# Will this change to a Trainium2 kernel pass its check?

The kernel runs 3 model parts in a row (gemma270, modernb, openelm) on the 8 cores of one Trainium2 chip. It is written with Tile and Bass and kept as a source tree under src/, which a build step joins into one file. The check builds it, runs it in the instruction-level simulator with the race detector on, and compares the outputs with a reference. The source before the change passes.

## The change

~~~diff
--- a/src/common/stream.py
+++ b/src/common/stream.py
@@ -1,8 +1,8 @@
 from src.common.arena import BF16
-RING, PIECE, WINDOW = 8, 2560, 6
+RING, PIECE, WINDOW = 10, 2560, 6
 class Load:
     def __init__(self, tensor, dst, src, span):
-        self.tensor, self.dst, self.src, self.span = tensor, dst, src, span
+        self.tensor, self.dst, self.src, self.span, self.sem = tensor, dst, src, span, None
         count, parts = dst.shape[1:3]
         size = (span.stop - span.start) // count
         step, cut = max(1, PIECE // size), -(-size // PIECE)
@@ -10,7 +10,7 @@
         self.pieces = [(slice(i, min(i + step, count)), part) for i in range(0, count, step) for part in cuts]
 class Stream:
     def __init__(self, k):
-        self.k, self.shelf, self.loads, self.sent, self.piece, self.live = k, k.arena.shelf["ring"], [], 0, 0, {}
+        self.k, self.shelf, self.loads, self.sent, self.turn, self.live = k, k.arena.shelf["ring"], [], 0, 0, {}
         self.sems = [k.tc.alloc_semaphore(f"stream{i}") for i in range(RING)]
     def plan(self, name, shape, src, rows=slice(None), view=None):
         size = 2
@@ -35,26 +35,29 @@
                 break
             self.sent += 1
         return out
-    def send(self, most=None, after=(), pieces=None):
+    def next(self):
+        self.turn += 1
+        return self.sems[self.turn % RING]
+    def send(self, most=None, after=(), pieces=None, window=WINDOW):
         nc, table, under_way = self.k.nc, {}, []
         todo = self.ready(most, pieces)
         if not todo:
             return
-        with self.k.tc.tile_critical(name=f"stream{self.piece}", done=table):
+        with self.k.tc.tile_critical(name=f"stream{self.turn}", done=table):
             if after:
                 nc.sync.clobber_nop([nc.sync.lower_ap(t[:]) for t in after])
+            last = {}
             for load, piece in todo:
-                if len(under_way) >= WINDOW:
-                    nc.sync.wait_ge(*under_way[-WINDOW])
-                sem = self.sems[self.piece % RING]
+                if len(under_way) >= window:
+                    nc.sync.wait_ge(*under_way[-window])
+                sem = load.sem = load.sem or self.next()
                 under_way.append((sem, 16 * sum(sem is other for other, _ in under_way) + 16))
                 nc.sync.dma_start(load.dst[:, *piece], load.src[:, *piece]).then_inc(sem, 16)
-                table[under_way[-1]] = [load.tensor[:]]
-                self.piece += 1
-            table[under_way[0]].extend(t[:] for t in after)
+                last[load] = under_way[-1]
+            table |= {point: [load.tensor[:]] for load, point in last.items()}
+            table[last[todo[0][0]]].extend(t[:] for t in after)
     def hold(self, *tensors):
-        sem, nc = self.sems[self.piece % RING], self.k.nc
-        self.piece += 1
+        sem, nc = self.next(), self.k.nc
         with self.k.tc.tile_critical(name="hold", done={(sem, 1): [t[:] for t in tensors]}):
             nc.sync.keepalive_nop([nc.sync.lower_ap(t[:]) for t in tensors]).then_inc(sem, 1)
     def end(self):
--- a/src/gemma/kv.py
+++ b/src/gemma/kv.py
@@ -5,35 +5,26 @@
 from src.gemma.config import CH, EPS, HALVES, KV
 ACT = mybir.ActivationFunctionType
 ALU = mybir.AluOpType
-def project(k, l, t, w):
+def make(k, l, t, w):
     nc, n, pl = k.nc, t.n, k.g
-    bk, bv = (k.arena.bank[i] for i in KV[t.g][:2])
-    with Section(k, f"g{l}_kv_{t.g.name}") as s:
-        pk, pv = wide(bk, [HALVES, n]), wide(bv, [256])[:n]
+    bk, bv, bs = (k.arena.bank[i] for i in KV[t.g])
+    pk, pv, total = wide(bk, [HALVES, n]), wide(bv, [256])[:n], wide(bs, [n])
+    with Section(k, "kv") as s:
         for e in range(HALVES):
             for ch in range(CH):
-                mm = nc.tensor.matmul(pk[:, e, :], w.k[:, ch, 128 * e : 128 * e + 128], t.h[:, ch, :], start=ch == 0, stop=ch == CH - 1)
-        s.wait(nc.scalar, s.pe(mm))
+                nc.tensor.matmul(pk[:, e, :], w.k[:, ch, 128 * e : 128 * e + 128], t.h[:, ch, :], start=ch == 0, stop=ch == CH - 1)
+        nc.scalar.activation(t.ksq[:], pk, ACT.Square)
         for ch in range(CH):
-            mm = nc.tensor.matmul(pv, t.h[:, ch, :], w.v[:, ch, :], start=ch == 0, stop=ch == CH - 1)
-        valued = s.pe(mm)
-        s.act(nc.scalar.activation(t.ksq[:], pk, ACT.Square))
+            if ch == 3:
+                summed = norms.sums(k, s, total, t.ksq)
+            nc.tensor.matmul(pv, t.h[:, ch, :], w.v[:, ch, :], start=ch == 0, stop=ch == CH - 1)
         for e in range(HALVES):
-            s.act(nc.scalar.activation(t.kg[:, e, :], pk[:, e, :], ACT.Copy, scale=pl.knorm.cols[:, e, l : l + 1]))
-        s.wait(nc.scalar, valued)
-        s.act(nc.scalar.activation(t.vs[:], pv, ACT.Copy))
-        s.ends(pe=[w.k, w.v, t.h, bk, bv], act=[bk, bv, t.ksq, t.kg, t.vs, pl.knorm.cols])
-def turn(k, l, t):
-    nc, n, c, bank = k.nc, t.n, k.c, k.arena.bank[KV[t.g][2]]
-    with Section(k, f"g{l}_kturn_{t.g.name}") as s:
-        total = wide(bank, [n])
-        rooted = norms.root(k, s, t.rk[:], total, c.eps(256, EPS), norms.sums(k, s, total, t.ksq))
-        s.dve(nc.vector.tensor_tensor(t.kt[:], t.kg[:], t.cos[:].unsqueeze(1).broadcast_to([128, HALVES, n]), ALU.mult))
+            nc.scalar.activation(t.kg[:, e, :], pk[:, e, :], ACT.Copy, scale=pl.knorm.cols[:, e, l : l + 1])
+        norms.root(k, s, t.rk[:], total, k.c.eps(256, EPS), summed)
+        nc.scalar.activation(t.vs[:], pv, ACT.Copy)
+        nc.vector.tensor_tensor(t.kt[:], t.kg[:], t.cos[:].unsqueeze(1).broadcast_to([128, HALVES, n]), ALU.mult)
         for e in range(HALVES):
-            turned = s.dve(nc.vector.tensor_tensor(t.ku[:, e, :], t.kg[:, 1 - e, :], t.sin[:, e, :], ALU.mult))
-        s.wait(nc.vector, turned)
-        turned = s.dve(nc.vector.tensor_tensor(t.kt[:], t.kt[:], t.ku[:], ALU.add))
-        s.wait(nc.vector, turned, rooted)
-        s.dve(nc.vector.tensor_tensor(t.ks[:], t.kt[:], t.rk[:].unsqueeze(1).broadcast_to([128, HALVES, n]), ALU.mult))
-        s.ends(pe=[t.ksq, c.ones, bank], act=[bank, t.rk, c.epsilon], dve=[t.kg, t.kt, t.ku, t.cos, t.sin, t.rk, t.ks])
+            nc.vector.tensor_tensor(t.ku[:, e, :], t.kg[:, 1 - e, :], t.sin[:, e, :], ALU.mult)
+        nc.vector.tensor_tensor(t.kt[:], t.kt[:], t.ku[:], ALU.add)
+        nc.vector.tensor_tensor(t.ks[:], t.kt[:], t.rk[:].unsqueeze(1).broadcast_to([128, HALVES, n]), ALU.mult)
 
--- a/src/gemma/order.py
+++ b/src/gemma/order.py
@@ -37,10 +37,9 @@
     a, b = (pl.tok[g] for g in GROUPS)
     if l == 0:
         with Flow(k, "g0_keys"):
-            kv.project(k, l, a, w)
             load.angles(k, a)
+            kv.make(k, l, a, w)
             load.enter(k, b)
-            kv.turn(k, l, a)
         send(k, l, a)
         load.mask(k)
     with Flow(k, f"g{l}_ask"):
@@ -48,10 +47,10 @@
         norm.root(k, b, ((ENTER[B][2], 0), DOWN[B][2])[l])
         norm.pre(k, b)
         query.project(k, l, a, w)
-        kv.project(k, l, b, w)
+        list(query.turn(k, a))
         if l == 0:
             load.angles(k, b)
-        kv.turn(k, l, b)
+        kv.make(k, l, b, w)
     send(k, l, b)
     k.stream.send(after=[b.ks, b.vs])
     if l == 1:
@@ -60,15 +59,14 @@
         query.project(k, l, b, w)
         attend(k, l, a, b, w)
         gated(k, l, a, b, w)
-    k.stream.free(w.k, w.v, w.q, w.o, *w.gate, *w.up)
-    k.stream.send((2, 4)[l])
+        down(k, l, a, b, w)
+    k.stream.free(w.k, w.v, w.q, w.o, *w.gate, *w.up, w.down)
     if l == 0:
+        k.stream.send(2, window=4)
         ahead.loads(k)
-    with Flow(k, f"g{l}_down"):
-        down(k, l, a, b, w)
-    k.stream.free(w.down)
-    if l == 0:
         send(k, 1, a)
+    else:
+        k.stream.send(4, window=4)
 def gated(k, l, a, b, w):
     nc, pl = k.nc, k.g
     norm.weigh(k, b, OUT[B][0], pl.norm[2 + l])
@@ -102,15 +100,16 @@
     else:
         hand.pick(k, a, 8, 32)
     proj.down(k, l, b, w, range(2, 5))
+    norm.weigh(k, b, DOWN[B][0], pl.norm[6 + l])
     if l == 0:
         norm.root(k, a, DOWN[A][2])
         norm.pre(k, a)
-    norm.weigh(k, b, DOWN[B][0], pl.norm[6 + l])
     norm.root(k, b, DOWN[B][1])
     if l == 0:
+        beat(k, 3, 2, 4)
         norm.post(k, b)
-        kv.project(k, 1, a, k.gw[1])
-        kv.turn(k, 1, a)
+        kv.make(k, 1, a, k.gw[1])
+        beat(k, 3, 4, 4)
     else:
         hand.pick_ahead(k, b, 40, 32)
         hand.hand(k, (5, 6))
@@ -127,13 +126,15 @@
     query.roots(k, l, a)
     score[0](), score[1]()
     query.roots(k, l, b)
-    score[4](A)
     top[0](), soft[0](), top[1](), soft[1]()
-    beat(k, 4, 4, 4)
+    asked = query.turn(k, b)
+    next(asked)
+    beat(k, 4, 5, 4)
     scale[0](), turn[0]()
-    beat(k, 4, 2, 4)
+    next(asked)
     scale[1](), turn[1]()
-    score[3](A), mix[0](), keep[0](), mix[1](), keep[1]()
+    next(asked)
+    score[4](A), mix[0](), keep[0](), score[3](A), mix[1](), keep[1]()
     score[4](B), score[3](B)
     top[4](), soft[4](), top[3](), soft[3]()
     if l:
--- a/src/gemma/query.py
+++ b/src/gemma/query.py
@@ -7,31 +7,26 @@
 ALU = mybir.AluOpType
 def project(k, l, t, w):
     nc, n, pl = k.nc, t.n, k.g
-    banks = [k.arena.bank[i] for i in QUERY[t.g]]
-    with Section(k, f"g{l}_query_{t.g.name}") as s:
-        for e in range(HALVES):
-            pq = wide(banks[e], [HEADS, n])
-            for h in range(HEADS):
-                at = 256 * h + 128 * e
-                for ch in range(CH):
-                    mm = nc.tensor.matmul(pq[:, h, :], w.q[:, ch, at : at + 128], t.h[:, ch, :], start=ch == 0, stop=ch == CH - 1)
-            asked = s.pe(mm)
-            s.wait(nc.scalar, asked)
-            gained = s.act(nc.scalar.activation(t.qg[:, e], pq, ACT.Copy, scale=pl.qnorm.cols[:, e, l : l + 1]))
-            s.act(nc.scalar.activation(t.qsq[:, e].rearrange("p b h a -> p h b a"), pq.rearrange("p h (b a) -> p h b a", a=32), ACT.Square))
-            s.wait(nc.vector, gained)
-            s.dve(nc.vector.tensor_tensor(t.qt[:, e], t.qg[:, e], t.cos[:].unsqueeze(1).broadcast_to([128, HEADS, n]), ALU.mult))
-        for e in range(HALVES):
-            turned = s.dve(nc.vector.tensor_tensor(t.qu[:, e], t.qg[:, 1 - e], t.sin[:, e, :].unsqueeze(1).broadcast_to([128, HEADS, n]), ALU.mult))
-        s.wait(nc.vector, turned)
-        for e in range(HALVES):
-            split = [a[:, e].rearrange("p h (b a) -> p h b a", a=32) for a in (t.qt, t.qu)]
-            s.dve(nc.vector.tensor_tensor(t.q[:, e].rearrange("p b h a -> p h b a"), *split, ALU.add))
-        s.ends(
-            pe=[w.q, t.h, *banks],
-            act=[*banks, t.qg, t.qsq, pl.qnorm.cols],
-            dve=[t.qg, t.cos, t.sin, t.qt, t.qu, t.q],
-        )
+    for e in range(HALVES):
+        pq = wide(k.arena.bank[QUERY[t.g][e]], [HEADS, n])
+        for h in range(HEADS):
+            at = 256 * h + 128 * e
+            for ch in range(CH):
+                nc.tensor.matmul(pq[:, h, :], w.q[:, ch, at : at + 128], t.h[:, ch, :], start=ch == 0, stop=ch == CH - 1)
+        nc.scalar.activation(t.qg[:, e], pq, ACT.Copy, scale=pl.qnorm.cols[:, e, l : l + 1])
+        nc.scalar.activation(t.qsq[:, e].rearrange("p b h a -> p h b a"), pq.rearrange("p h (b a) -> p h b a", a=32), ACT.Square)
+def turn(k, t):
+    nc, every = k.nc, [128, HEADS, t.n]
+    for e in range(HALVES):
+        nc.vector.tensor_tensor(t.qt[:, e], t.qg[:, e], t.cos[:].unsqueeze(1).broadcast_to(every), ALU.mult)
+    yield
+    for e in range(HALVES):
+        nc.vector.tensor_tensor(t.qu[:, e], t.qg[:, 1 - e], t.sin[:, e, :].unsqueeze(1).broadcast_to(every), ALU.mult)
+    yield
+    for e in range(HALVES):
+        split = [a[:, e].rearrange("p h (b a) -> p h b a", a=32) for a in (t.qt, t.qu)]
+        nc.vector.tensor_tensor(t.q[:, e].rearrange("p b h a -> p h b a"), *split, ALU.add)
+    yield
 def roots(k, l, t):
     nc, c, n, bank = k.nc, k.c, t.n, k.arena.bank[ROWS[t.g]]
     with Section(k, f"g{l}_roots_{t.g.name}") as s:
~~~

## Review

The diff rewrites Stream.send, hold and the semaphore choice in src/common/stream.py, with RING raised to 10 and one semaphore per load. What do ready, plan, free and end in that file do with pieces, slots and semaphores?

~~~text
$ cat -n src/common/stream.py | sed -n '1,75p'
1	from src.common.arena import BF16
2	RING, PIECE, WINDOW = 8, 2560, 6
3	class Load:
4	    def __init__(self, tensor, dst, src, span):
5	        self.tensor, self.dst, self.src, self.span = tensor, dst, src, span
6	        count, parts = dst.shape[1:3]
7	        size = (span.stop - span.start) // count
8	        step, cut = max(1, PIECE // size), -(-size // PIECE)
9	        cuts = [slice(parts * i // cut, parts * (i + 1) // cut) for i in range(cut)]
10	        self.pieces = [(slice(i, min(i + step, count)), part) for i in range(0, count, step) for part in cuts]
11	class Stream:
12	    def __init__(self, k):
13	        self.k, self.shelf, self.loads, self.sent, self.piece, self.live = k, k.arena.shelf["ring"], [], 0, 0, {}
14	        self.sems = [k.tc.alloc_semaphore(f"stream{i}") for i in range(RING)]
15	    def plan(self, name, shape, src, rows=slice(None), view=None):
16	        size = 2
17	        for n in shape[1:]:
18	            size *= n
19	        if self.shelf.at + size > self.shelf.end:
20	            self.shelf.reopen()
21	        first = self.shelf.at
22	        tensor = self.shelf.put(name, shape, BF16)
23	        self.loads.append(Load(tensor, view(tensor[:]) if view else tensor[rows], src, range(first, self.shelf.at)))
24	        return tensor
25	    def ready(self, most, pieces):
26	        out = []
27	        for load in self.loads[self.sent : self.sent + (most or len(self.loads))]:
28	            held = [other for name, other in self.live.items() if name != load.tensor.name]
29	            if any(load.span.start < other.stop and other.start < load.span.stop for other in held):
30	                break
31	            self.live[load.tensor.name] = load.span
32	            while load.pieces and len(out) != pieces:
33	                out.append((load, load.pieces.pop(0)))
34	            if load.pieces:
35	                break
36	            self.sent += 1
37	        return out
38	    def send(self, most=None, after=(), pieces=None):
39	        nc, table, under_way = self.k.nc, {}, []
40	        todo = self.ready(most, pieces)
41	        if not todo:
42	            return
43	        with self.k.tc.tile_critical(name=f"stream{self.piece}", done=table):
44	            if after:
45	                nc.sync.clobber_nop([nc.sync.lower_ap(t[:]) for t in after])
46	            for load, piece in todo:
47	                if len(under_way) >= WINDOW:
48	                    nc.sync.wait_ge(*under_way[-WINDOW])
49	                sem = self.sems[self.piece % RING]
50	                under_way.append((sem, 16 * sum(sem is other for other, _ in under_way) + 16))
51	                nc.sync.dma_start(load.dst[:, *piece], load.src[:, *piece]).then_inc(sem, 16)
52	                table[under_way[-1]] = [load.tensor[:]]
53	                self.piece += 1
54	            table[under_way[0]].extend(t[:] for t in after)
55	    def hold(self, *tensors):
56	        sem, nc = self.sems[self.piece % RING], self.k.nc
57	        self.piece += 1
58	        with self.k.tc.tile_critical(name="hold", done={(sem, 1): [t[:] for t in tensors]}):
59	            nc.sync.keepalive_nop([nc.sync.lower_ap(t[:]) for t in tensors]).then_inc(sem, 1)
60	    def end(self):
61	        assert self.sent == len(self.loads), f"not loaded: {[load.tensor.name for load in self.loads[self.sent :]]}"
62	    def free(self, *tensors):
63	        for tensor in tensors:
64	            del self.live[tensor.name]
65	def packed(matrix, rows=128):
66	    return matrix.rearrange("(p c) n -> p c n", p=rows)
67	def blocks(matrix, rows=128):
68	    return matrix.rearrange("(c p) n -> p c n", p=rows)
69	def groups(matrix, each, rows=128):
70	    return matrix.rearrange("(c p e) n -> p c e n", p=rows, e=each)
71	def grouped(each):
72	    return lambda t: t.rearrange("p (c e) n -> p c e n", e=each)
~~~

Lines 2 and 43 to 54 show that before the change each piece took the next of 8 semaphores, so with window 6 no wait point was overtaken by a later piece; now pieces of one load share one, and the wait at -window can name a count that several in-flight pieces raise. Hazards: shared-count waits, more than 10 loads in one send, reuse by hold, ring bytes after later frees, and bank or tile order in kv.make. Where does the library define tile_critical with its done table?

~~~text
$ grep -rnE 'def tile_critical|done_table|race.*sem|semaphore race|SemaphoreRace' lib/concourse
(library or docs, not printed)
~~~

Which pages of docs/ describe the race rule for semaphores, the done table, and the order in which DMA transfers of one queue raise a semaphore?

~~~text
$ grep -rnE 'done=|done table|out of order|in order|semaphore.*race|race.*semaphore|same semaphore|one semaphore' docs
(library or docs, not printed)
~~~

The grep in lib pointed to tile_critical at tile_rust.pyi:849 and the detector stub; the docs grep pointed to 02-tile.md:118-160 on done sections and 05-dma-engines.md:152 on shared counts, which warns that with two transfers in flight on one semaphore the later one's increments can help to fill the count awaited for the earlier one. How does Tile treat the semaphore values of a done section: what must values cover, and who guards a semaphore shared by sections?

~~~text
$ cat -n docs/trainium-docs/programming-models/02-tile.md | sed -n '116,182p'
(library or docs, not printed)
~~~

05-dma-engines.md:152 warns of two transfers in flight with one semaphore, which the pieces of one load in the changed send of the diff can now be. Does that page, near that line, say when such a shared semaphore is legal and when the simulator rejects it?

~~~text
$ cat -n docs/trainium-docs/engines/05-dma-engines.md | sed -n '148,158p'
(library or docs, not printed)
~~~

The number of pieces and loads in one send decides whether a wait at -window lands inside a multi-piece load and whether more than 10 loads share semaphores. Which calls of stream.send, hold, plan and free are in src/?

~~~text
$ grep -rnE 'stream\.(send|hold|free|plan|end)\(|plan\(' src
src/modernb/order.py:18:    k.stream.send(after=[k.m.hand])
src/modernb/order.py:45:    k.stream.free(w.k, w.q, w.v, w.o, w.gate, w.up, w.down)
src/modernb/order.py:46:    k.stream.send(5)
src/modernb/plan.py:43:        def plan(name, rows, cols, split=packed):
src/modernb/plan.py:44:            return k.stream.plan("m_w" + name, [P, rows // P, cols], split(k.ins["modernb_w_" + name][:, :]))
src/modernb/plan.py:45:        self.k, self.q, self.v = (plan(n, D, D) for n in "kqv")
src/modernb/plan.py:46:        self.o = plan("o", D, D, blocks)
src/modernb/plan.py:47:        self.gate, self.up = plan("gate", D, 1152), plan("up", D, 1152)
src/modernb/plan.py:48:        self.down = k.stream.plan("m_wdown", [P, HT, D], groups(k.ins["modernb_w_down"][:, :], EACH), view=grouped(EACH))
src/gemma/order.py:18:    k.stream.send(3)
src/gemma/order.py:56:    k.stream.send(after=[b.ks, b.vs])
src/gemma/order.py:63:    k.stream.free(w.k, w.v, w.q, w.o, *w.gate, *w.up)
src/gemma/order.py:64:    k.stream.send((2, 4)[l])
src/gemma/order.py:69:    k.stream.free(w.down)
src/gemma/plan.py:67:        def plan(name, rows, cols, each=None, first=0):
src/gemma/plan.py:71:            return k.stream.plan(name, shape, **split)
src/gemma/plan.py:72:        self.k, self.v, self.q = plan("k", D, 256), plan("v", D, 256), plan("q", D, 1024)
src/gemma/plan.py:73:        self.o = plan("o", 1024, D, HALVES)
src/gemma/plan.py:74:        halves = [[plan(name, D, 1024, first=first) for name in ("gate", "up")] for first in (0, 1024)]
src/gemma/plan.py:76:        self.down = plan("down", 2048, D, EACH)
src/common/stream.py:15:    def plan(self, name, shape, src, rows=slice(None), view=None):
src/openelm/order.py:12:    k.stream.free(k.kpast)
src/openelm/order.py:13:    k.stream.send(after=[k.m.rows])
src/openelm/order.py:28:    k.stream.hold(pl.every)
src/openelm/order.py:35:    k.stream.hold(pl.parts)
src/openelm/order.py:41:    k.stream.end()
src/openelm/plan.py:50:    return k.stream.plan("e_" + name, [P, PAIRS, KT * 64], src, rows=slice(first, first + ROWS))
src/openelm/plan.py:55:            return plan("e_w" + n, [P, CH, width], groups(ins["openelm_w_" + n][:, :], EACH), view=grouped(EACH))
src/openelm/plan.py:58:        self.o = plan("e_wo", [P, QT, D], blocks(ins["openelm_w_o"][:, :]))
src/openelm/plan.py:61:        self.down = plan("e_wdown", [P, HT - 1, D], blocks(down[: P * (HT - 1), :]))
src/openelm/plan.py:62:        self.down2 = plan("e_wdown2", [P, 1, D], blocks(down[HIDDEN - P :, :]))
~~~

The two pages show that ordering the instructions of a body against each other is left to the kernel, also with done=; they also warn that with two transfers in flight on one semaphore the later one can help to fill the lower count. The grep for callers shows six gemma plans or more, and, among gemma's sends, one with no limit, at gemma/order.py:56. What does the detector stub, at race_detector.pyi:42, call a SemaphoreRace?

~~~text
$ cat -n lib/concourse/race_detector.pyi | sed -n '1,75p'
(library or docs, not printed)
~~~

Where do the docs describe what the detector reports when a wait can be met by increments in more than one way, and how transfers of one queue count as ordered?

~~~text
$ grep -rnE 'SemaphoreRace|race detector.{0,80}(queue|semaphore|increment)|(unordered|different|ambiguous).{0,40}increment' docs
(nothing)
~~~

The caller list shows gemma/order.py:18, 56 and 64 as sends whose piece counts decide the windows. What shapes do the plans in gemma/plan.py have, and in which plan order do they stand?

~~~text
$ cat -n src/gemma/plan.py | sed -n '60,80p'
60	        self.places = k.arena.shelf["side"].put("g_places", [P, 256], F32)
61	        self.place = k.arena.shelf["side"].put("g_place", [P, 1], F32)
62	        self.norm = Gains(k, "g_norm", ["gemma270_g_" + n for n in ("a", "a2", "m", "m2")], D, CH, 1.0, D**0.5)
63	        self.qnorm = Gains(k, "g_qnorm", ["gemma270_g_qn"], 256, 1, 0.0, 16.0 * 0.0625)
64	        self.knorm = Gains(k, "g_knorm", ["gemma270_g_kn"], 256, 1, 0.0, 16.0)
65	class Weights:
66	    def __init__(self, k, layer):
67	        def plan(name, rows, cols, each=None, first=0):
68	            src = k.ins["gemma270_w_" + name][layer, :, first : first + cols]
69	            name, shape = f"g{layer}_{name}{first or ''}", [P, rows // P, cols]
70	            split = dict(src=groups(src, each), view=grouped(each)) if each else dict(src=packed(src))
71	            return k.stream.plan(name, shape, **split)
72	        self.k, self.v, self.q = plan("k", D, 256), plan("v", D, 256), plan("q", D, 1024)
73	        self.o = plan("o", 1024, D, HALVES)
74	        halves = [[plan(name, D, 1024, first=first) for name in ("gate", "up")] for first in (0, 1024)]
75	        self.gate, self.up = zip(*halves)
76	        self.down = plan("down", 2048, D, EACH)
~~~

The stub shows SemaphoreRace as a subclass of RaceCondition, without its rule, and the docs name no such class. Plan lines 72 to 76 give nine loads a layer, where gate, up and q each take several pieces of 2560 bytes or less, so waits at -window on a shared count occur. In which docs lines is the simulator's treatment of transfers sharing a semaphore given?

~~~text
$ grep -rnE '([Rr]ace detector|[Ss]imulator|CoreSim).{0,160}(semaphore|in flight|increment|sem )' docs/trainium-docs/programming-models
(nothing)
~~~

That search of the programming-model pages showed nothing. The open hazard is still the wait at -window in the changed send, which names the count of an early piece of a load whose later pieces are already queued on the same semaphore. Do any lines of docs/ tell whether the simulator raises an error when a second transfer is issued on a semaphore with a lower wait pending?

~~~text
$ grep -rnE 'race detector|share[sd]? (a|one|the) semaphore|intermediate (value|count|threshold)|ambiguous|semaphore race|wait.{0,30}could be met' docs/trainium-docs
(library or docs, not printed)
~~~

The detector's own rule was not found, so the shared-count hazard stays open on the detector's side. A second hazard is that the diff moves send(2) behind down, whose kv.make reads gw[1].k and gw[1].v at l == 0. How large is the ring shelf, in which order are Weights planned, and can the unlimited send at gemma/order.py:56 have sent those two already?

~~~text
$ grep -rnE 'ring\"|ring=|Shelf\(|Weights\(|def reopen|\.end\b|def beat|\.gw\b|def send|KPast|pieces=' src
src/gemma/order.py:36:    pl, w = k.g, k.gw[l]
src/gemma/order.py:112:        kv.project(k, 1, a, k.gw[1])
src/gemma/order.py:118:def send(k, l, t):
src/common/arena.py:12:    "ring": (108 * 1024, 99 * 1024 + 512),
src/common/arena.py:19:        self.first, self.at, self.end = arena.base + first, arena.base + first, arena.base + first + size
src/common/arena.py:20:    def reopen(self):
src/common/arena.py:28:        assert self.at <= self.end, f"shelf {self.name} is full at {name}: {self.at - self.end} bytes over"
src/common/arena.py:36:        self.shelf = {name: Shelf(self, name) for name in MAP}
src/common/stream.py:13:        self.k, self.shelf, self.loads, self.sent, self.piece, self.live = k, k.arena.shelf["ring"], [], 0, 0, {}
src/common/stream.py:19:        if self.shelf.at + size > self.shelf.end:
src/common/stream.py:38:    def send(self, most=None, after=(), pieces=None):
src/common/pulse.py:3:def beat(k, bank, count, width=1):
src/openelm/order.py:41:    k.stream.end()
src/kernel.py:17:        self.gw = [plan.Weights(self, l) for l in range(2)]
src/kernel.py:18:        self.m, self.mw = m_plan.Plan(self), m_plan.Weights(self)
src/kernel.py:20:        self.e, self.ew = e_plan.Plan(self), e_plan.Weights(self)
~~~

The grep shows the ring at 99 * 1024 + 512 = 101888 bytes (arena.py:12). With D = 640 and P = 128, likely values that were not read, layer 0 takes 87040 bytes and g1_k and g1_v end at 92160, so the send at order.py:56 likely carries both before down. The detector's rule for a shared count was not found. Does the run reject the window waits on a semaphore with later pieces in flight?

## Verdict

1. The change gives each load one semaphore for its pieces, with RING at 10, and moves the send of gemma/order.py:64 behind down.
2. Ring bytes: send(2) now follows down, where kv.make reads g1_k and g1_v. By arena.py:12, stream.py:19-20 and gemma/plan.py:72-76, with the likely D = 640, layer 0 holds 87040 of 101888 bytes and those two end at 92160. They overlap no live span in ready, so the send at order.py:56 takes them: likely closed.
3. Number of semaphores: that send likely holds six loads of layer 0 and two of layer 1, below 10. The later sends were not counted.
4. Window waits, before: each piece took the next of 8 semaphores (stream.py:49) and the window was 6, so no later piece had raised the count waited for.
5. Now the wait at under_way[-window] can name count 16 of a load whose pieces 2, 3 and 4 are already queued on the same semaphore. Tile adds no waits between the instructions of a body (02-tile.md:118), and 05-dma-engines.md:152 says that, with both in flight on one semaphore, a later transfer can help to fill such a count before the earlier one has fully landed. This weighs most and likely fires as a semaphore race; the detector's own rule was not read, so it is open.
6. Banks and engine order in kv.make, query.turn and beat stay open with less weight; the code of Section and of beat was not read.

Forecast: semaphore race.

## The check

~~~text
tile_stack_gemma270_modernb_openelm.py: 43 modules, 1936 lines
E   concourse.bass_interp.WorkerRaceCondition: Worker process crashed during simulation: 4 (exit code 1), 7 (exit code 1), 8 (exit code 1)
E   Worker 4 raised bass_rust.SemaphoreRace: SP (I-703) waits for semaphore $115 stream4 >= 16, which can be met by SP (I-696) (incremented it to 16) and also by SP (I-699) (incremented it to 64): on hardware the wait may pass after either.
E   (The other workers' errors are in this exception's `raised`, and on stderr.)
1 failed
~~~

## Finding the cause

The run answered the open question: the detector rejects SP's wait for stream4 >= 16, because increments to 16 and to 64 can both meet it. Workers 4, 7 and 8 crashed. Do workers 7 and 8 name the same wait, and does check.log show any other kind of error?

~~~text
$ grep -rnE 'Race|can be met|Conflict|uninitialized|[Dd]eadlock|assert|in flight' check.log
29:bass_rust.SemaphoreRace: SP (I-703) waits for semaphore $115 stream4 >= 16, which can be met by SP (I-696) (incremented it to 16) and also by SP (I-699) (incremented it to 64): on hardware the wait may pass after either.
43:bass_rust.SemaphoreRace: SP (I-703) waits for semaphore $115 stream4 >= 16, which can be met by SP (I-696) (incremented it to 16) and also by SP (I-699) (incremented it to 64): on hardware the wait may pass after either.
57:bass_rust.SemaphoreRace: SP (I-703) waits for semaphore $115 stream4 >= 16, which can be met by SP (I-696) (incremented it to 16) and also by SP (I-699) (incremented it to 64): on hardware the wait may pass after either.
71:E   concourse.bass_interp.WorkerRaceCondition: Worker process crashed during simulation: 4 (exit code 1), 7 (exit code 1), 8 (exit code 1)
72:E   Worker 4 raised bass_rust.SemaphoreRace: SP (I-703) waits for semaphore $115 stream4 >= 16, which can be met by SP (I-696) (incremented it to 16) and also by SP (I-699) (incremented it to 64): on hardware the wait may pass after either.
~~~

What does the changed send look like in src/ now, around the window wait?

~~~text
$ cat -n src/common/stream.py | sed -n '36,66p'
36	            self.sent += 1
37	        return out
38	    def next(self):
39	        self.turn += 1
40	        return self.sems[self.turn % RING]
41	    def send(self, most=None, after=(), pieces=None, window=WINDOW):
42	        nc, table, under_way = self.k.nc, {}, []
43	        todo = self.ready(most, pieces)
44	        if not todo:
45	            return
46	        with self.k.tc.tile_critical(name=f"stream{self.turn}", done=table):
47	            if after:
48	                nc.sync.clobber_nop([nc.sync.lower_ap(t[:]) for t in after])
49	            last = {}
50	            for load, piece in todo:
51	                if len(under_way) >= window:
52	                    nc.sync.wait_ge(*under_way[-window])
53	                sem = load.sem = load.sem or self.next()
54	                under_way.append((sem, 16 * sum(sem is other for other, _ in under_way) + 16))
55	                nc.sync.dma_start(load.dst[:, *piece], load.src[:, *piece]).then_inc(sem, 16)
56	                last[load] = under_way[-1]
57	            table |= {point: [load.tensor[:]] for load, point in last.items()}
58	            table[last[todo[0][0]]].extend(t[:] for t in after)
59	    def hold(self, *tensors):
60	        sem, nc = self.next(), self.k.nc
61	        with self.k.tc.tile_critical(name="hold", done={(sem, 1): [t[:] for t in tensors]}):
62	            nc.sync.keepalive_nop([nc.sync.lower_ap(t[:]) for t in tensors]).then_inc(sem, 1)
63	    def end(self):
64	        assert self.sent == len(self.loads), f"not loaded: {[load.tensor.name for load in self.loads[self.sent :]]}"
65	    def free(self, *tensors):
66	        for tensor in tensors:
~~~

Lines 29, 43, 57 and 72 of check.log name the same wait, stream4 >= 16; line 71 lists the crashed workers, and no other kind of error appears in that grep. Lines 51 to 56 now in src/ show the cause. Is the race gone, and does the check pass, when the window waits only at the last point of a load?

The message names SP's wait for stream4 >= 16, which the increment to 16 (I-696) and the increment to 64 (I-699) can both meet. In src/common/stream.py line 53 now gives all pieces of a load one semaphore, so four pieces raise stream4 to 16, 32, 48 and 64. Line 52 still waits for under_way[-window], here the first piece, while the three later pieces of that load are already in flight on the same semaphore. By the message the wait may pass after either increment, so the count 16 does not prove the first piece. Before the change each piece took the next of 8 semaphores with a window of 6, so no such wait had a later increment in flight. A wait is unambiguous at the last point of a load, which last already holds.

~~~diff
--- a/src/common/stream.py
+++ b/src/common/stream.py
@@ -48,7 +48,7 @@
                 nc.sync.clobber_nop([nc.sync.lower_ap(t[:]) for t in after])
             last = {}
             for load, piece in todo:
-                if len(under_way) >= window:
+                if len(under_way) >= window and under_way[-window] in last.values():
                     nc.sync.wait_ge(*under_way[-window])
                 sem = load.sem = load.sem or self.next()
                 under_way.append((sem, 16 * sum(sem is other for other, _ in under_way) + 16))
~~~

The semaphore race on stream4 likely disappears, because a wait then names the full count of a load, which needs all its pieces. More than window pieces can be in flight inside a long load. The check likely passes; hazards in the reordered gemma code were not all read.

~~~text
tile_stack_gemma270_modernb_openelm.py: 43 modules, 1936 lines
Relative error of output 0 in the simulator: 5.701e-03
Relative error of output 1 in the simulator: 6.490e-03
Relative error of output 2 in the simulator: 6.877e-03
1 passed
~~~

## Why

In src/common/stream.py the changed send gives all pieces of one load the same semaphore, while its window wait can still name the count of an early piece, under_way[-window], after later pieces of that load have been sent. The run reported a SemaphoreRace: SP waits for stream4 >= 16, which the increment to 16 and the increment to 64 can both meet. The patch lets the window wait only when that point is in last.values(); with the rest of the change kept, the check passed, which bears the mechanism out.

To carry away: in these runs, a window wait on an early piece's count failed while later pieces had been sent on the same semaphore, and what held was a semaphore per piece from a ring larger than the window, or one per load with window waits only at a load's last point.

Read before the verdict: src/common/stream.py:1-75, docs/trainium-docs/programming-models/02-tile.md:116-182, docs/trainium-docs/engines/05-dma-engines.md:148-158, lib/concourse/race_detector.pyi:1-75, src/gemma/plan.py:60-80.
